# Will this change to a Trainium2 kernel pass its check?

The kernel runs 3 model parts in a row (gptneo, difft, gpt2xl) on the 8 cores of one Trainium2 chip. It is written with Tile and Bass and kept as a source tree under src/, which a build step joins into one file. The check builds it, runs it in the instruction-level simulator with the race detector on, and compares the outputs with a reference. The source before the change passes.

## The change

~~~diff
--- a/src/common/norm.py
+++ b/src/common/norm.py
@@ -17,11 +17,11 @@
     k1 = full + bool(rest) if k1 is None else k1
     return [(128, slice(k0, min(k1, full)))] + ([(rest, slice(full, full + 1))] if rest and k1 > full else [])
 def rsqrt_of(ctx, sums, count, eps, n):
-    v = ctx.small.tile([128, n], F32, name="var", tag="var")
+    v = ctx.small.tile([128, n], F32, name="var", tag="var", bufs=2)
     ctx.nc.vector.tensor_scalar(out=v[:], in0=sums, scalar1=1.0 / count, scalar2=eps, op0=ALU.mult, op1=ALU.add)
     return rsqrt(ctx, v[:])
 def mean_of(ctx, x16, count, n, plus=None):
-    mean = ctx.small.tile([128, n], F32, name="mean", tag="mean")
+    mean = ctx.small.tile([128, n], F32, name="mean", tag="mean", bufs=2)
     sums = column_sums(ctx, x16, count, n)
     if plus is None:
         ctx.nc.vector.tensor_scalar_mul(out=mean[:], in0=sums, scalar1=1.0 / count)
@@ -53,7 +53,7 @@
         out.send(piece)
 def mean_f32(ctx, out, x, count, n):
     nc = ctx.nc
-    total = ctx.small.tile([128, n], F32, name="block_sum", tag="block_sum")
+    total = ctx.small.tile([128, n], F32, name="block_sum", tag="block_sum", bufs=2)
     nc.vector.tensor_reduce(out=total[:], in_=x.rearrange("p k n -> p n k"), axis=AXIS.X, op=ALU.add)
     bank = ctx.mm("st")[:, 0:n]
     nc.tensor.matmul(bank, lhsT=ctx.arena["c.ones"][:], rhs=total[:], start=True, stop=True)
--- a/src/common/rsqrt.py
+++ b/src/common/rsqrt.py
@@ -4,8 +4,8 @@
 STEPS = ((0.703952253, 0.703952253 * 2.38924456), (0.5, 1.5))
 def rsqrt(ctx, v, name="rsqrt"):
     nc, (p, n) = ctx.nc, v.shape
-    y = ctx.small.tile([128, n], F32, name=name, tag=name)[0:p, :]
-    t = ctx.small.tile([128, n], F32, name=name + "_t", tag=name + "_t")[0:p, :]
+    y = ctx.small.tile([128, n], F32, name=name, tag=name, bufs=2)[0:p, :]
+    t = ctx.small.tile([128, n], F32, name=name + "_t", tag=name + "_t", bufs=2)[0:p, :]
     bits = t.bitcast(mybir.dt.int32)
     nc.vector.tensor_scalar(out=bits, in0=v.bitcast(mybir.dt.int32), scalar1=1, scalar2=None, op0=ALU.logical_shift_right)
     nc.vector.tensor_scalar(out=y.bitcast(mybir.dt.int32), in0=bits, scalar1=-1, scalar2=MAGIC, op0=ALU.mult, op1=ALU.add)
--- a/src/difft/attn.py
+++ b/src/difft/attn.py
@@ -2,7 +2,7 @@
 from src.common.norm import rsqrt_of
 from src.common.softmax import add_mask, exp_rows, pipeline
 from src.common.transpose import turn
-from src.common.types import ACTF, ALU, BF16, F32
+from src.common.types import ACTF, ALU, BF16
 from src.difft.config import CHUNKS, E, EPS, OUT_SCALE, VE, tokens
 def attention(ctx, c):
     nc, a = ctx.nc, ctx.arena
@@ -29,7 +29,7 @@
         keys, m = u[1] + 1, ctx.mm()[:, 0:VE]
         for j in range(keys):
             nc.tensor.matmul(m, lhsT=turned[u][:, j, :], rhs=v[:, j, :], start=j == 0, stop=j == keys - 1)
-        sq, total = ctx.work.tile([128, VE], F32, name="mix_sq", tag="mix_sq"), ctx.tiny("mix_ss")
+        sq, total = ctx.work.tile([128, VE], BF16, name="mix_sq", tag="mix_sq", bufs=1), ctx.tiny("mix_ss")
         nc.scalar.activation(out=sq[:], in_=m, func=ACTF.Square, accum_out=total[:])
         r = rsqrt_of(ctx, total[:], VE, EPS, 1)
         nc.vector.tensor_scalar_mul(out=r, in0=r, scalar1=OUT_SCALE)
--- a/src/difft/config.py
+++ b/src/difft/config.py
@@ -9,8 +9,8 @@
     return OWN * len(CHUNKS[c])
 def first_slot(c):
     return OWN if c == "a" else 0
-_AT = {"a": dict(rd0="d.fa", h01="g.db", o1="d.fa", dn1="d.qb", mid1="d.fa", h0="g.ub", qkv="g.ub", att="g.db", o="g.db", mid="g.db", up="d.fa", dn="d.fa", fin="d.qb", out="d.ab"),
-       "b": dict(rd0="d.ub", h01="d.qb", o1="x.a", dn1="x.f", mid1="d.ub", h0="d.fa", qkv="d.qb", att="d.ab", o="d.ab", mid="x.a", up="d.ub", dn="d.db", fin="x.f", out="end")}
+_AT = {"a": dict(rd0="d.fa", h01="g.db", o1="d.fa", dn1="d.qb", mid1="d.fa", h0="g.ub", qkv="g.ub", att="g.db", o="g.db", mid="g.db", up="d.fa", dn="d.fa", fin="d.qb", out="d.ub", out1="d.db"),
+       "b": dict(rd0="d.ub", h01="d.qb", o1="x.a", dn1="x.f", mid1="d.ub", h0="d.fa", qkv="d.qb", att="d.ab", o="d.ab", mid="x.a", up="d.ub", dn="d.db", fin="x.f", out="end", out1="end")}
 def _per_chunk(name, size, first, last):
     return {f"d.{name}.{c}": (size(c), _AT[c].get(first, first), _AT[c].get(last, last)) for c in CHUNKS}
 BUFFERS = {
@@ -41,7 +41,7 @@
     **_per_chunk("sd", lambda c: KD * tokens(c) * 2, "rd0", "dn1"),
     **_per_chunk("rd", lambda c: KD * tokens(c) * 2, "rd0", "fin"),
     **_per_chunk("y", lambda c: KD * slots(c) * 2, "fin", "end"),
-    **_per_chunk("nat", lambda c: D * 2, "fin", "out"),
+    **_per_chunk("nat", lambda c: D * 2, "out", "out1"),
 }
 EXCHANGES = {}
 for _c in CHUNKS:
--- a/src/difft/ffn.py
+++ b/src/difft/ffn.py
@@ -9,7 +9,7 @@
     def done(m, bank):
         f, is_up = m
         if not is_up:
-            gates[f] = ctx.work.tile([128, 512], F32, name="silu", tag="silu")
+            gates[f] = ctx.work.tile([128, 384], F32, name="silu", tag="silu")
             ctx.nc.scalar.activation(out=gates[f][:, 0:n], in_=bank, func=ACTF.Silu)
         else:
             ctx.nc.vector.tensor_tensor(out=hid[:, f, :], in0=bank, in1=gates[f][:, 0:n], op=ALU.mult)
--- a/src/difft/qkv.py
+++ b/src/difft/qkv.py
@@ -8,8 +8,8 @@
     view = bank.rearrange("p (h two a) -> p h two a", h=4, two=2)
     cos = trig[:, 0, g, :].unsqueeze(1).unsqueeze(1).broadcast_to([128, 4, 2, 48])
     sin = trig[:, 1, g, :].unsqueeze(1).broadcast_to([128, 4, 48])
-    by_cos = ctx.work.tile([128, 4, 2, 48], F32, name="by_cos", tag="by_cos")
-    by_sin = ctx.work.tile([128, 4, 2, 48], F32, name="by_sin", tag="by_sin")
+    by_cos = ctx.work.tile([128, 4, 2, 48], F32, name="by_cos", tag="by_cos", bufs=1)
+    by_sin = ctx.work.tile([128, 4, 2, 48], F32, name="by_sin", tag="by_sin", bufs=1)
     out = ctx.work.tile([128, 4, 2, 48], BF16, name="turned", tag="turned")
     nc.vector.tensor_tensor(out=by_cos[:], in0=view, in1=cos, op=ALU.mult)
     nc.vector.tensor_tensor(out=by_sin[:, :, 0, :], in0=view[:, :, 1, :], in1=sin, op=ALU.mult)
--- a/src/gpt2xl/config.py
+++ b/src/gpt2xl/config.py
@@ -14,17 +14,17 @@
     "x.cols": (91 * 4, "g.qa", "end"),
     "x.cols.rows": (256, "load", "g.qa"),
     "x.mask": (4, "load", "x.a"),
-    "x.raw": (RAW * STAGE * 512, "g.db", "d.ab"),
-    "x.kT": (2 * B * PITCH * 2, "d.fa", "x.a"),
+    "x.raw": (RAW * STAGE * 512, "g.ob", "g.ob"),
+    "x.kT": (2 * B * PITCH * 2, "g.ob", "x.a"),
     "x.v": (B * 256 * 2, "d.ab", "x.a"),
-    "x.qz": (6 * ZPITCH * 2, "d.fa", "x.a"),
+    "x.qz": (6 * ZPITCH * 2, "d.ab", "x.a"),
     "x.x3": (SLOTS * 2, "d.qb", "x.a"),
     "x.hs": (SLOTS * 2, "d.qb", "x.a"),
     "x.h": (8 * SLOTS * 2, "d.qb", "x.a"),
     "x.x3b": (SLOTS * 4, "d.qb", "d.ub"),
     "x.mean": (OWN * 4, "d.qb", "d.ub"),
-    "x.qT": (2 * B * 4, "x.a", "x.a"),
-    "x.vT": (2 * B * 4, "x.a", "x.a"),
+    "x.qT": (2 * B * 4, "d.ab", "x.a"),
+    "x.vT": (2 * B * 4, "d.ab", "x.a"),
     "x.mixT": (2 * B * 2, "x.a", "x.a"),
     "x.so": (8 * SLOTS * 2, "x.a", "d.ub"),
     "x.ro": (8 * SLOTS * 2, "x.a", "d.ub"),
--- a/src/gpt2xl/load.py
+++ b/src/gpt2xl/load.py
@@ -37,18 +37,17 @@
     for n, raw in enumerate(ctx.x_raw):
         _past(ctx, raw, "gpt2xl_k_past", n * STAGE)
 def keys(ctx):
-    nc, arena = ctx.nc, ctx.arena
-    kT = arena.new("x.kT", [128, 2, B, PITCH], BF16)
-    nc.gpsimd.memset(arena.new("x.qz", [128, 2, 3, ZPITCH], BF16)[:], 0.0)
+    kT = ctx.arena.new("x.kT", [128, 2, B, PITCH], BF16)
     for n, b in enumerate(range(0, B, STAGE)):
         raw = ctx.x_raw[n % RAW]
         for pair in range(2):
             bank = turn(ctx, [raw[:, j, 2 * pair : 2 * pair + 2, :].rearrange("p h e -> p (h e)") for j in range(STAGE)], 128, 128)
-            evac(ctx, kT[:, pair, b : b + STAGE, 0:PAST], bank)
+            evac(ctx, kT[:, pair, b : b + STAGE, 0:PAST], bank, on="act")
             if pair and b + RAW * STAGE < B:
                 _past(ctx, raw, "gpt2xl_k_past", b + RAW * STAGE)
             yield True
 def values(ctx):
+    ctx.nc.gpsimd.memset(ctx.arena.new("x.qz", [128, 2, 3, ZPITCH], BF16)[:], 0.0)
     ctx.xv = []
     for b in range(0, B, STAGE):
         ctx.xv.append(ctx.arena.piece("x.v", b * 512, [128, STAGE, 4, 64], BF16))
--- a/src/gptneo/config.py
+++ b/src/gptneo/config.py
@@ -7,8 +7,8 @@
     return 128 * len(CHUNKS[c])
 def slots(c):
     return OWN * len(CHUNKS[c])
-_AT = {"a": dict(o1="g.ob", dn1="g.ub", qkv="g.qa", att="g.qb", o="g.qb", mid="g.ob", up="g.fa", dn="g.fa", fin="g.ub", next="g.db", d_mid="g.db"),
-       "b": dict(o1="g.fa", dn1="d.fa", qkv="g.qb", att="g.ob", o="g.ob", mid="g.fa", up="g.ub", dn="g.db", fin="d.fa", next="d.qb", d_mid="x.a")}
+_AT = {"a": dict(sum="g.fa", o1="g.ob", dn1="g.ub", qkv="g.qa", att="g.qb", o="g.qb", mid="g.ob", up="g.fa", dn="g.fa", fin="g.ub", out="d.ub", out1="d.db"),
+       "b": dict(sum="g.db", o1="g.fa", dn1="d.fa", qkv="g.qb", att="g.ob", o="g.ob", mid="g.fa", up="g.ub", dn="g.db", fin="d.fa", out="d.ub", out1="d.db")}
 def _per_chunk(name, size, first, last):
     return {f"g.{name}.{c}": (size(c), _AT[c].get(first, first), _AT[c].get(last, last)) for c in CHUNKS}
 BUFFERS = {
@@ -41,8 +41,8 @@
     **_per_chunk("hid", lambda c: KF * tokens(c) * 2, "up", "dn"),
     **_per_chunk("sd", lambda c: KD * tokens(c) * 2, "dn", "dn1"),
     **_per_chunk("rd", lambda c: KD * tokens(c) * 2, "dn", "fin"),
-    **_per_chunk("y", lambda c: KD * slots(c) * 2, "fin", "d_mid"),
-    **_per_chunk("nat", lambda c: D * 2, "fin", "next"),
+    **_per_chunk("y", lambda c: KD * slots(c) * 2, "sum", "out"),
+    **_per_chunk("nat", lambda c: D * 2, "out", "out1"),
 }
 EXCHANGES = {}
 for _c in CHUNKS:
--- a/src/gptneo/finish.py
+++ b/src/gptneo/finish.py
@@ -3,13 +3,14 @@
 from src.common.types import BF16
 from src.difft import config as difft
 from src.gptneo.config import CHUNKS, D, KD, OWN, slots
+def sums(ctx, c):
+    yield from ctx.ex[f"g.d.{c}"].sums(ctx.arena.new(f"g.y.{c}", [128, KD, slots(c)], BF16))
 def finish(ctx, c):
-    a, nc, n = ctx.arena, ctx.nc, slots(c)
-    y = a.new(f"g.y.{c}", [128, KD, n], BF16)
+    a, nc, y = ctx.arena, ctx.nc, ctx.arena[f"g.y.{c}"]
     first, m = difft.first_slot(c), difft.slots(c)
-    yield from ctx.ex[f"g.d.{c}"].sums(y)
     nc.vector.tensor_add(out=y[:], in0=y[:], in1=a[f"g.x1.{c}"][:])
     yield from norm(ctx, ctx.ex[f"d.h0.{c}"], y[:, 0 : difft.KD, first : first + m], difft.D, m, difft.EPS, ctx.d("g_a"))
-    yield True
-    yield from output.own_tokens(ctx, 0, y, D, CHUNKS[c], OWN, a.new(f"g.nat.{c}", [n, D], BF16))
+def out(ctx, c):
+    a = ctx.arena
+    yield from output.own_tokens(ctx, 0, a[f"g.y.{c}"], D, CHUNKS[c], OWN, a.new(f"g.nat.{c}", [slots(c), D], BF16))
 
--- a/src/schedule.py
+++ b/src/schedule.py
@@ -28,33 +28,32 @@
 def g_qb(c):
     weave(g_qkv.qkv(c, "b"), (chain(g_attn.attention(c, "a"), g_oproj.project(c, "a")), 1, 1))
 def g_ob(c):
-    weave(g_attn.attention(c, "b"), (g_oproj.middle(c, "a"), 3, 1.5))
+    x_load.first_keys(c)
+    weave(g_attn.attention(c, "b"), (x_load.keys(c), 2, 0.7), (g_oproj.middle(c, "a"), 3, 1.5))
     run(g_oproj.project(c, "b"))
 def g_fa(c):
-    weave(chain(g_ffn.up(c, "a"), g_ffn.down(c, "a")), (g_oproj.middle(c, "b"), 6, 2.5))
+    weave(chain(g_ffn.up(c, "a"), g_ffn.down(c, "a")), (g_oproj.middle(c, "b"), 6, 2.5), (g_finish.sums(c, "a"), 23, 4))
 def g_ub(c):
     d_load.weights1(c)
-    weave(g_ffn.up(c, "b"), (g_finish.finish(c, "a"), 2, 1), (d_qkv.qkv(c, "a"), 11, 1.5))
+    weave(g_ffn.up(c, "b"), (g_finish.finish(c, "a"), 4, 1), (d_qkv.qkv(c, "a"), 11, 1.5))
 def g_db(c):
     d_load.weights2(c)
-    x_load.first_keys(c)
-    weave(g_ffn.down(c, "b"), (chain(d_attn.attention(c, "a"), d_oproj.project(c, "a")), 1, 1.2), (d_oproj.middle(c, "a"), 13, 1))
+    weave(g_ffn.down(c, "b"), (chain(d_attn.attention(c, "a"), d_oproj.project(c, "a")), 1, 1.2), (g_finish.sums(c, "b"), 7, 4), (d_oproj.middle(c, "a"), 14, 1))
 def d_fa(c):
-    keys = c.keys = x_load.keys(c)
-    weave(chain(part(keys, 6), d_ffn.up(c, "a"), d_ffn.down(c, "a")), (g_finish.finish(c, "b"), 1, 1.5))
+    weave(chain(d_ffn.up(c, "a"), d_ffn.down(c, "a")), (g_finish.finish(c, "b"), 1, 3))
 def d_qb(c):
-    weave(d_qkv.qkv(c, "b"), (chain(d_finish.finish(c, "a"), x_qkv.first_norm(c), d_finish.out(c, "a")), 3, 1.5))
+    weave(d_qkv.qkv(c, "b"), (chain(d_finish.finish(c, "a"), x_qkv.first_norm(c)), 5, 1.5))
 def d_ab(c):
     x_load.weights1(c)
     x_load.values(c)
-    weave(d_attn.attention(c, "b"), (c.keys, 1, 1))
+    weave(d_attn.attention(c, "b"), (x_qkv.qkv(c), 1, 0.6))
     run(d_oproj.project(c, "b"))
 def x_a(c):
-    weave(chain(x_qkv.qkv(c), x_attn.attention(c), x_oproj.project(c)), (d_oproj.middle(c, "b"), 9, 3))
+    weave(chain(x_attn.attention(c), x_oproj.project(c)), (d_oproj.middle(c, "b"), 4, 3))
 def d_ub(c):
     x_load.weights2(c)
     x_load.weights3(c)
-    weave(d_ffn.up(c, "b"), (x_oproj.middle(c), 3, 2))
+    weave(d_ffn.up(c, "b"), (x_oproj.middle(c), 3, 2), (chain(g_finish.out(c, "a"), g_finish.out(c, "b"), d_finish.out(c, "a")), 2, 0.7))
 def d_db(c):
     run(d_ffn.down(c, "b"))
 def x_f(c):
~~~

## Review

The diff moves first and last stages of arena entries such as x.raw, x.kT, x.qz, x.qT and g.nat. What buffers stand beside them in src/gpt2xl/config.py, and do x.qz, x.qT and x.vT begin at the stage in which they are now first used?

~~~text
$ cat -n src/gpt2xl/config.py | sed -n '1,70p'
1	B, D, E, PAST, HID, QKV = 48, 1600, 64, 128, 800, 256
2	KD, KF = -(-D // 128), -(-HID // 128)
3	EPS, SCALE = 1e-5, 0.125
4	KEYS, PITCH = PAST + 1, PAST + 2
5	GROUP, ZPITCH = 16, 16 * 34
6	STAGE, RAW = 8, 2
7	OWN, OWNERS = 8, 6
8	SLOTS = KD * OWN
9	BUFFERS = {
10	    "x.wqkv": (KD * 3 * QKV * 2, "d.ab", "x.a"),
11	    "x.wo": (2 * D * 2, "d.ab", "x.a"),
12	    "x.wup": (KD * HID * 2, "d.ub", "x.f"),
13	    "x.wdn": (KF * D * 2, "d.ub", "x.f"),
14	    "x.cols": (91 * 4, "g.qa", "end"),
15	    "x.cols.rows": (256, "load", "g.qa"),
16	    "x.mask": (4, "load", "x.a"),
17	    "x.raw": (RAW * STAGE * 512, "g.db", "d.ab"),
18	    "x.kT": (2 * B * PITCH * 2, "d.fa", "x.a"),
19	    "x.v": (B * 256 * 2, "d.ab", "x.a"),
20	    "x.qz": (6 * ZPITCH * 2, "d.fa", "x.a"),
21	    "x.x3": (SLOTS * 2, "d.qb", "x.a"),
22	    "x.hs": (SLOTS * 2, "d.qb", "x.a"),
23	    "x.h": (8 * SLOTS * 2, "d.qb", "x.a"),
24	    "x.x3b": (SLOTS * 4, "d.qb", "d.ub"),
25	    "x.mean": (OWN * 4, "d.qb", "d.ub"),
26	    "x.qT": (2 * B * 4, "x.a", "x.a"),
27	    "x.vT": (2 * B * 4, "x.a", "x.a"),
28	    "x.mixT": (2 * B * 2, "x.a", "x.a"),
29	    "x.so": (8 * SLOTS * 2, "x.a", "d.ub"),
30	    "x.ro": (8 * SLOTS * 2, "x.a", "d.ub"),
31	    "x.yo": (SLOTS * 2, "d.ub", "d.ub"),
32	    "x.x1": (SLOTS * 4, "d.ub", "end"),
33	    "x.hs2": (SLOTS * 2, "d.ub", "x.f"),
34	    "x.h2": (8 * SLOTS * 2, "d.ub", "x.f"),
35	    "x.hid": (KF * B * 2, "x.f", "x.f"),
36	    "x.sd": (8 * SLOTS * 2, "d.db", "end"),
37	    "x.rd": (8 * SLOTS * 2, "d.db", "end"),
38	    "x.y": (SLOTS * 2, "end", "end"),
39	    "x.rows": (D * 2, "end", "end"),
40	    "x.all": (8 * D * 2, "end", "end"),
41	}
42	EXCHANGES = {
43	    "x.h0": ("tokens", "x.hs", "x.h", KD, OWN, 1),
44	    "x.o": ("sums", "x.so", "x.ro", KD, OWN, 1),
45	    "x.h1": ("tokens", "x.hs2", "x.h2", KD, OWN, 1),
46	    "x.d": ("sums", "x.sd", "x.rd", KD, OWN, 1),
47	}
48	_ALL = ("core_a", "core_b", "hbm")
49	SHARDS = {"gpt2xl_w_up": (None, _ALL), "gpt2xl_b_up": (_ALL,), "gpt2xl_w_down": (_ALL, None)}
~~~

src/gpt2xl/config.py shows x.qz, x.qT and x.vT now begin at d.ab in the diff, the stage where x_qkv.qkv moves; x.v and x.wqkv begin there as well. How does the arena place entries, and what does it do on overlap or early request? The diff uses ctx.arena, so src/common/arena.py is likely its source.

~~~text
$ cat -n src/common/arena.py | sed -n '1,80p'
1	import random
2	from src.common.types import size_of
3	LINE = 64
4	def _place(names, spans):
5	    placed, offsets = [], {}
6	    for name in names:
7	        size, lo, hi = spans[name]
8	        spot = 0
9	        for start, end in sorted((o, o + n) for o, n, a, b in placed if a <= hi and lo <= b):
10	            if spot + size <= start:
11	                break
12	            spot = max(spot, end)
13	        placed.append((spot, size, lo, hi))
14	        offsets[name] = spot
15	    return offsets, max(o + n for o, n, _, _ in placed)
16	def pack(buffers, order, tries=60):
17	    at, spans = {s: n for n, s in enumerate(order)}, {}
18	    for name, (size, first, last) in buffers.items():
19	        spans[name] = (-(-size // LINE) * LINE, at[first], at[last])
20	        assert at[first] <= at[last], name
21	    need = max(sum(n for n, lo, hi in spans.values() if lo <= s <= hi) for s in range(len(order)))
22	    draw, names = random.Random(1), sorted(spans, key=lambda b: (-spans[b][0], b))
23	    best = _place(names, spans)
24	    for _ in range(tries):
25	        if best[1] > need:
26	            noise = {b: spans[b][0] * (spans[b][2] - spans[b][1] + 1) ** draw.uniform(0, 1) * draw.uniform(0.5, 1.5) for b in names}
27	            best = min(best, _place(sorted(names, key=lambda b: -noise[b]), spans), key=lambda r: r[1])
28	    return best
29	class Arena:
30	    def __init__(self, pool, buffers, order):
31	        self.pool, self.buffers, self.tiles = pool, buffers, {}
32	        self.offsets, self.used = pack(buffers, order)
33	    def new(self, name, shape, dtype):
34	        free = size_of(dtype)
35	        for n in shape[1:]:
36	            free *= n
37	        assert free <= self.buffers[name][0], (name, free, self.buffers[name])
38	        assert name not in self.tiles, name
39	        self.tiles[name] = self.pool.tile(list(shape), dtype, name=name.replace(".", "_"), offset=self.offsets[name])
40	        return self.tiles[name]
41	    def piece(self, name, at, shape, dtype):
42	        free = size_of(dtype)
43	        for n in shape[1:]:
44	            free *= n
45	        assert at + free <= self.buffers[name][0], (name, at, free)
46	        key = f"{name}.{at}"
47	        self.tiles[key] = self.pool.tile(list(shape), dtype, name=key.replace(".", "_"), offset=self.offsets[name] + at)
48	        return self.tiles[key]
49	    def __getitem__(self, name):
50	        return self.tiles[name]
~~~

The entries of src/gpt2xl/config.py set the stage ranges, while the uses set the true lifetimes. Which tiles does x_qkv.qkv, now woven in d.ab by the diff, read and write, on which engines, and does it create x.mixT or any other entry before its stage? Its file is likely src/gpt2xl/qkv.py.

~~~text
$ cat -n src/gpt2xl/qkv.py | sed -n '1,70p'
1	from src.common.matmul import weights_still
2	from src.common.norm import blocks, mean_f32, mean_of, norm, spread
3	from src.common.types import ALU, BF16, F32
4	from src.gpt2xl.config import B, D, EPS, GROUP, KD, OWN, OWNERS, PAST, QKV, SCALE
5	def first_norm(ctx):
6	    a, nc, n = ctx.arena, ctx.nc, OWN
7	    x3, h = a.new("x.x3", [128, KD, n], BF16), ctx.ex["x.h0"]
8	    nc.gpsimd.memset(x3[:, KD - 1, :], 0.0)
9	    nc.gpsimd.memset(h.own(0)[:, KD - 1, :], 0.0)
10	    odd = a["d.y.a"][:].rearrange("p k (j two) -> p k j two", two=2)[:, :, :, 1]
11	    nc.vector.tensor_copy(out=x3[:, 0:12, :], in_=odd)
12	    nc.vector.tensor_copy(out=x3[0:64, 12, :], in_=odd[0:64, 0, :])
13	    yield from norm(ctx, h, x3, D, n, EPS, ctx.x("g_a"), ctx.x("b_a"), mean_of(ctx, x3, D, n))
14	    yield True
15	    x3b = a.new("x.x3b", [128, KD, n], F32)
16	    nc.vector.tensor_tensor(out=x3b[:], in0=x3[:], in1=spread(ctx.x("b_o"), n), op=ALU.add)
17	    mean_f32(ctx, a.new("x.mean", [128, n], F32)[:], x3b[:], D, n)
18	def sequences(gathered):
19	    rows = dict(blocks(D))
20	    return lambda k: gathered(k)[0 : rows[k], 0:OWNERS, :]
21	def qkv(ctx):
22	    a, nc = ctx.arena, ctx.nc
23	    qT, vT = a.new("x.qT", [128, 2, B], F32), a.new("x.vT", [128, 2, B], F32)
24	    kT, qz = a["x.kT"], a["x.qz"]
25	    def done(m, bank):
26	        what, pair = m
27	        bias = ctx.x(f"b_{what}", pair)
28	        if what == "q":
29	            nc.vector.tensor_scalar(out=qT[:, pair, :], in0=bank, scalar1=bias, scalar2=SCALE, op0=ALU.add, op1=ALU.mult)
30	            for half in range(2):
31	                spots = qz[64 * half : 64 * half + 64, pair, :, :].rearrange("p g (i w) -> p g i w", w=34)[:, :, :, half]
32	                nc.vector.tensor_copy(out=spots, in_=qT[64 * half : 64 * half + 64, pair, :].rearrange("p (g i) -> p g i", i=GROUP))
33	        elif what == "k":
34	            nc.vector.tensor_scalar(out=kT[:, pair, :, PAST], in0=bank, scalar1=bias, scalar2=None, op0=ALU.add)
35	        else:
36	            nc.vector.tensor_scalar(out=vT[:, pair, :], in0=bank, scalar1=bias, scalar2=None, op0=ALU.add)
37	    def weight(k, m):
38	        col = "qkv".index(m[0]) * QKV + m[1] * 128
39	        return ctx.xw["qkv"](k)[:, col : col + 128]
40	    yield from weights_still(ctx, [((what, pair), 128) for what in "qkv" for pair in range(2)], range(KD), weight, sequences(ctx.ex["x.h0"]), B, done)
~~~

The diff rewrites most stages of src/schedule.py. In which order do the stages follow each other, and where are weave, chain and part defined?

~~~text
$ cat -n src/schedule.py | sed -n '1,80p'
1	from src.common import consts
2	from src.common.order import chain, part, run, weave
3	from src.common.shared import open_exchange
4	from src.difft import attn as d_attn, ffn as d_ffn, finish as d_finish, load as d_load, oproj as d_oproj, qkv as d_qkv
5	from src.gpt2xl import attn as x_attn, ffn as x_ffn, load as x_load, oproj as x_oproj, qkv as x_qkv
6	from src.gptneo import attn as g_attn, ffn as g_ffn, finish as g_finish, load as g_load, oproj as g_oproj, qkv as g_qkv
7	def start(c):
8	    g_load.rows(c)
9	    consts.make(c)
10	    g_load.columns(c)
11	    g_load.more_columns(c)
12	    d_load.small(c)
13	    c.g1.turn()
14	    g_qkv.layer_norm(c)
15	    g_load.weights1(c)
16	    x_load.small(c)
17	    g_load.weights2(c)
18	def prepare(c):
19	    c.g.turn()
20	    yield True
21	    yield from g_load.residual(c)
22	    yield True
23	    d_load.work(c)
24	    yield True
25	    c.x.turn()
26	def g_qa(c):
27	    weave(g_qkv.qkv(c, "a"), (prepare(c), 4, 1))
28	def g_qb(c):
29	    weave(g_qkv.qkv(c, "b"), (chain(g_attn.attention(c, "a"), g_oproj.project(c, "a")), 1, 1))
30	def g_ob(c):
31	    weave(g_attn.attention(c, "b"), (g_oproj.middle(c, "a"), 3, 1.5))
32	    run(g_oproj.project(c, "b"))
33	def g_fa(c):
34	    weave(chain(g_ffn.up(c, "a"), g_ffn.down(c, "a")), (g_oproj.middle(c, "b"), 6, 2.5))
35	def g_ub(c):
36	    d_load.weights1(c)
37	    weave(g_ffn.up(c, "b"), (g_finish.finish(c, "a"), 2, 1), (d_qkv.qkv(c, "a"), 11, 1.5))
38	def g_db(c):
39	    d_load.weights2(c)
40	    x_load.first_keys(c)
41	    weave(g_ffn.down(c, "b"), (chain(d_attn.attention(c, "a"), d_oproj.project(c, "a")), 1, 1.2), (d_oproj.middle(c, "a"), 13, 1))
42	def d_fa(c):
43	    keys = c.keys = x_load.keys(c)
44	    weave(chain(part(keys, 6), d_ffn.up(c, "a"), d_ffn.down(c, "a")), (g_finish.finish(c, "b"), 1, 1.5))
45	def d_qb(c):
46	    weave(d_qkv.qkv(c, "b"), (chain(d_finish.finish(c, "a"), x_qkv.first_norm(c), d_finish.out(c, "a")), 3, 1.5))
47	def d_ab(c):
48	    x_load.weights1(c)
49	    x_load.values(c)
50	    weave(d_attn.attention(c, "b"), (c.keys, 1, 1))
51	    run(d_oproj.project(c, "b"))
52	def x_a(c):
53	    weave(chain(x_qkv.qkv(c), x_attn.attention(c), x_oproj.project(c)), (d_oproj.middle(c, "b"), 9, 3))
54	def d_ub(c):
55	    x_load.weights2(c)
56	    x_load.weights3(c)
57	    weave(d_ffn.up(c, "b"), (x_oproj.middle(c), 3, 2))
58	def d_db(c):
59	    run(d_ffn.down(c, "b"))
60	def x_f(c):
61	    weave(chain(x_ffn.up(c), x_ffn.down(c)), (d_finish.finish(c, "b"), 8, 4))
62	def end(c):
63	    run(d_finish.out(c, "b"), x_ffn.finish(c))
64	PHASES = [
65	    ("load", ("g.h0.a", "g.h0.b"), lambda c: start(c)),
66	    ("g.qa", (), lambda c: g_qa(c)),
67	    ("g.qb", ("g.o.a",), lambda c: g_qb(c)),
68	    ("g.ob", ("g.h1.a", "g.o.b"), lambda c: g_ob(c)),
69	    ("g.fa", ("g.h1.b", "g.d.a"), lambda c: g_fa(c)),
70	    ("g.ub", ("d.h0.a",), lambda c: g_ub(c)),
71	    ("g.db", ("g.d.b", "d.o.a", "d.h1.a"), lambda c: g_db(c)),
72	    ("d.fa", ("d.h0.b", "d.d.a"), lambda c: d_fa(c)),
73	    ("d.qb", ("x.h0",), lambda c: d_qb(c)),
74	    ("d.ab", ("d.o.b",), lambda c: d_ab(c)),
75	    ("x.a", ("d.h1.b", "x.o"), lambda c: x_a(c)),
76	    ("d.ub", ("x.h1", "d.d.b"), lambda c: d_ub(c)),
77	    ("d.db", ("x.d",), lambda c: d_db(c)),
78	    ("x.f", (), lambda c: x_f(c)),
79	    ("end", (), lambda c: end(c)),
80	]
~~~

src/schedule.py lists the phases from load to end, and x_qkv allocates x.qT and x.vT when woven into d.ab, matching the d.ab start in the diff. Arena.__init__ has pack set the offsets from the sizes and the declared phases, not from the uses. Which phases do the entries of src/difft/config.py, whose hunk changes nat and out, cover, and how many tokens does each chunk have for the 384 column silu tile?

~~~text
$ cat -n src/difft/config.py | sed -n '1,62p'
1	T, D, HID, E, VE = 512, 1536, 512, 96, 192
2	KD, KF = D // 128, HID // 128
3	EPS, SCALE, OUT_SCALE, LAM0 = 1e-5, 0.102062073, 0.4, 0.6
4	CHUNKS = {"a": (0,), "b": (1, 2, 3)}
5	OWN = 16
6	def tokens(c):
7	    return 128 * len(CHUNKS[c])
8	def slots(c):
9	    return OWN * len(CHUNKS[c])
10	def first_slot(c):
11	    return OWN if c == "a" else 0
12	_AT = {"a": dict(rd0="d.fa", h01="g.db", o1="d.fa", dn1="d.qb", mid1="d.fa", h0="g.ub", qkv="g.ub", att="g.db", o="g.db", mid="g.db", up="d.fa", dn="d.fa", fin="d.qb", out="d.ab"),
13	       "b": dict(rd0="d.ub", h01="d.qb", o1="x.a", dn1="x.f", mid1="d.ub", h0="d.fa", qkv="d.qb", att="d.ab", o="d.ab", mid="x.a", up="d.ub", dn="d.db", fin="x.f", out="end")}
14	def _per_chunk(name, size, first, last):
15	    return {f"d.{name}.{c}": (size(c), _AT[c].get(first, first), _AT[c].get(last, last)) for c in CHUNKS}
16	BUFFERS = {
17	    "d.wqkv": (KD * 576 * 2, "g.ub", "d.qb"),
18	    "d.wo": (2 * D * 2, "g.ub", "d.ab"),
19	    "d.wgu": (KD * 2 * HID * 2, "g.db", "d.ub"),
20	    "d.wdn": (KF * D * 2, "g.db", "d.db"),
21	    "d.cols": (24 * 4, "g.qa", "x.a"),
22	    "d.cols.rows": (256, "load", "g.qa"),
23	    "d.raw": (768 + 384, "load", "g.qa"),
24	    "d.trig": (4 * 2 * 48 * 2, "load", "d.qb"),
25	    "d.gh": (VE * 4, "g.qa", "d.ab"),
26	    "d.cut": (4, "g.qa", "d.ab"),
27	    "d.kT": (2 * T * 2, "g.ub", "d.ab"),
28	    "d.v": (4 * VE * 2, "g.ub", "d.ab"),
29	    **_per_chunk("h0s", lambda c: KD * slots(c) * 2, "h0", "h01"),
30	    **_per_chunk("h0", lambda c: KD * tokens(c) * 2, "h0", "qkv"),
31	    **_per_chunk("h0n", lambda c: KD * tokens(c) * 2, "qkv", "qkv"),
32	    **_per_chunk("qT", lambda c: 2 * tokens(c) * 2, "qkv", "att"),
33	    **_per_chunk("mixT", lambda c: 2 * tokens(c) * 2, "att", "o"),
34	    **_per_chunk("so", lambda c: KD * tokens(c) * 2, "o", "o1"),
35	    **_per_chunk("ro", lambda c: KD * tokens(c) * 2, "o", "mid"),
36	    **_per_chunk("yo", lambda c: KD * slots(c) * 2, "mid", "mid"),
37	    **_per_chunk("x1", lambda c: KD * slots(c) * 4, "mid", "fin"),
38	    **_per_chunk("hs", lambda c: KD * slots(c) * 2, "mid", "mid1"),
39	    **_per_chunk("hag", lambda c: KD * tokens(c) * 2, "mid", "up"),
40	    **_per_chunk("hid", lambda c: KF * tokens(c) * 2, "up", "dn"),
41	    **_per_chunk("sd", lambda c: KD * tokens(c) * 2, "rd0", "dn1"),
42	    **_per_chunk("rd", lambda c: KD * tokens(c) * 2, "rd0", "fin"),
43	    **_per_chunk("y", lambda c: KD * slots(c) * 2, "fin", "end"),
44	    **_per_chunk("nat", lambda c: D * 2, "fin", "out"),
45	}
46	EXCHANGES = {}
47	for _c in CHUNKS:
48	    EXCHANGES[f"d.h0.{_c}"] = ("tokens", f"d.h0s.{_c}", f"d.h0.{_c}", KD, slots(_c), 2)
49	    EXCHANGES[f"d.o.{_c}"] = ("sums", f"d.so.{_c}", f"d.ro.{_c}", KD, slots(_c), 2)
50	    EXCHANGES[f"d.h1.{_c}"] = ("tokens", f"d.hs.{_c}", f"d.hag.{_c}", KD, slots(_c), 2)
51	    EXCHANGES[f"d.d.{_c}"] = ("sums", f"d.sd.{_c}", f"d.rd.{_c}", KD, slots(_c), 2)
52	_ALL = ("core_a", "core_b", "hbm")
53	SHARDS = {
54	    **{f"difft_w_{n}": (None, _ALL) for n in ("q", "k", "v", "mgate", "mup")},
55	    "difft_w_o": (_ALL, None),
56	    "difft_w_mdown": (_ALL, None),
57	}
~~~

src/schedule.py imports weave, chain and run from src/common/order.py, and the diff adds sums with starts 23 and 7 plus rates. How does weave interpret the pair of numbers after a generator, and does it drain every side generator before it returns?

~~~text
$ cat -n src/common/order.py | sed -n '1,60p'
1	def run(*stages):
2	    for stage in stages:
3	        for _ in stage:
4	            pass
5	def weave(main, *sides):
6	    due = [float(start) for _, start, _ in sides]
7	    open_ = [True] * len(sides)
8	    for unit, _ in enumerate(main, 1):
9	        for n, (stage, _, every) in enumerate(sides):
10	            while open_[n] and unit >= due[n]:
11	                open_[n] = next(stage, None) is not None
12	                due[n] += every
13	    for n, (stage, _, _) in enumerate(sides):
14	        if open_[n]:
15	            run(stage)
16	def chain(*stages):
17	    for stage in stages:
18	        yield from stage
19	def part(stage, units):
20	    for _ in range(units):
21	        if next(stage, None) is None:
22	            return
23	        yield True
~~~

The diff cuts var, mean and block_sum to two buffers in src/common/norm.py, and the rsqrt tiles in src/common/rsqrt.py. Between the allocation of these tiles and their last reader, where does norm yield, so that a woven generator could take further slots of the same tag?

~~~text
$ cat -n src/common/norm.py | sed -n '1,70p'
1	from src.common.rsqrt import rsqrt
2	from src.common.types import ACTF, ALU, AXIS, BF16, F32
3	def blocks(count):
4	    return [(k, min(128, count - 128 * k)) for k in range(-(-count // 128))]
5	def spread(column, n):
6	    return column.unsqueeze(2).broadcast_to([column.shape[0], column.shape[1], n])
7	def over_blocks(row, k):
8	    return row.unsqueeze(1).broadcast_to([row.shape[0], k, row.shape[1]])
9	def column_sums(ctx, x, count, n):
10	    bank = ctx.mm("st")[:, 0:n]
11	    todo = blocks(count)
12	    for k, p in todo:
13	        ctx.nc.tensor.matmul(bank, lhsT=ctx.arena["c.ones16"][0:p, :], rhs=x[0:p, k, :], start=k == 0, stop=k == len(todo) - 1)
14	    return bank
15	def parts(count, k0=0, k1=None):
16	    full, rest = divmod(count, 128)
17	    k1 = full + bool(rest) if k1 is None else k1
18	    return [(128, slice(k0, min(k1, full)))] + ([(rest, slice(full, full + 1))] if rest and k1 > full else [])
19	def rsqrt_of(ctx, sums, count, eps, n):
20	    v = ctx.small.tile([128, n], F32, name="var", tag="var")
21	    ctx.nc.vector.tensor_scalar(out=v[:], in0=sums, scalar1=1.0 / count, scalar2=eps, op0=ALU.mult, op1=ALU.add)
22	    return rsqrt(ctx, v[:])
23	def mean_of(ctx, x16, count, n, plus=None):
24	    mean = ctx.small.tile([128, n], F32, name="mean", tag="mean")
25	    sums = column_sums(ctx, x16, count, n)
26	    if plus is None:
27	        ctx.nc.vector.tensor_scalar_mul(out=mean[:], in0=sums, scalar1=1.0 / count)
28	    else:
29	        ctx.nc.vector.scalar_tensor_tensor(out=mean[:], in0=sums, scalar=1.0 / count, in1=plus, op0=ALU.mult, op1=ALU.add)
30	    return mean
31	def norm(ctx, out, x, count, n, eps, gain, bias=None, mean=None):
32	    nc, k = ctx.nc, -(-count // 128)
33	    c = x
34	    if mean is not None:
35	        c = ctx.sums.tile([128, k, n], F32, name="centred", tag="centred")
36	        for p, ks in parts(count):
37	            nc.vector.tensor_tensor(out=c[0:p, ks, :], in0=x[0:p, ks, :], in1=over_blocks(mean[0:p, :], ks.stop - ks.start), op=ALU.subtract)
38	    sq = ctx.sums.tile([128, k, n], BF16, name="squares", tag="squares")
39	    for p, ks in parts(count):
40	        nc.scalar.activation(out=sq[0:p, ks, :], in_=c[0:p, ks, :], func=ACTF.Square)
41	    yield True
42	    r = rsqrt_of(ctx, column_sums(ctx, sq, count, n), count, eps, n)
43	    scaled = ctx.sums.tile([128, k, n], F32, name="scaled", tag="scaled")
44	    for piece in range(out.pieces):
45	        k0, k1 = out.span(piece)
46	        for p, ks in parts(count, k0, k1):
47	            own = out.own(piece)[0:p, ks.start - k0 : ks.stop - k0, :]
48	            part = scaled[0:p, ks, :]
49	            nc.vector.tensor_tensor(out=part, in0=c[0:p, ks, :], in1=over_blocks(r[0:p, :], ks.stop - ks.start), op=ALU.mult)
50	            nc.vector.tensor_tensor(out=own if bias is None else part, in0=part, in1=spread(gain[0:p, ks], n), op=ALU.mult)
51	            if bias is not None:
52	                nc.vector.tensor_tensor(out=own, in0=part, in1=spread(bias[0:p, ks], n), op=ALU.add)
53	        out.send(piece)
54	def mean_f32(ctx, out, x, count, n):
55	    nc = ctx.nc
56	    total = ctx.small.tile([128, n], F32, name="block_sum", tag="block_sum")
57	    nc.vector.tensor_reduce(out=total[:], in_=x.rearrange("p k n -> p n k"), axis=AXIS.X, op=ALU.add)
58	    bank = ctx.mm("st")[:, 0:n]
59	    nc.tensor.matmul(bank, lhsT=ctx.arena["c.ones"][:], rhs=total[:], start=True, stop=True)
60	    nc.vector.tensor_scalar_mul(out=out, in0=bank, scalar1=1.0 / count)
~~~

In norm.py, var, r and block_sum live within one stretch without a yield, while mean passes into norm and is read at lines 36-37, before the yield at 41. Weave drains all sides, and chunk a and b of difft have 128 and 384 tokens, so silu fits. src/schedule.py imports open_exchange from src/common/shared.py; what do sums and send there wait on?

~~~text
$ cat -n src/common/shared.py | sed -n '1,80p'
1	from src.common.types import BF16
2	def _tiles(ctx, name, shape, pieces):
3	    size = 2
4	    for s in shape:
5	        size *= s
6	    return [ctx.arena.piece(name, p * size, [128, *shape], BF16) for p in range(pieces)]
7	class Gathered:
8	    def __init__(self, ctx, send, recv, k, n, pieces):
9	        self.ctx, self.pieces, self.per, self.n = ctx, pieces, k // pieces, n
10	        self.mine = _tiles(ctx, send, (self.per, n), pieces)
11	        self.all = _tiles(ctx, recv, (8, self.per * n), pieces)
12	        self.exchange = ctx.mesh.open(recv, self.all)
13	    def own(self, p):
14	        return self.mine[p]
15	    def span(self, p):
16	        return p * self.per, (p + 1) * self.per
17	    def send(self, p):
18	        self.exchange.gather(p, self.mine[p][:].rearrange("p k n -> p (k n)"))
19	    def received(self, p):
20	        self.exchange.wait(self.ctx.nc.vector, p)
21	        return self.all[p][:].rearrange("p r (k n) -> p r k n", n=self.n)
22	    def __call__(self, k):
23	        self.exchange.wait(self.ctx.nc.tensor, k // self.per)
24	        return self.all[k // self.per][:].rearrange("p r (k n) -> p r k n", n=self.n)[:, :, k % self.per, :]
25	class Summed:
26	    def __init__(self, ctx, send, recv, k, n, pieces):
27	        self.ctx, self.pieces, self.per, self.n = ctx, pieces, k // pieces, n
28	        self.parts = _tiles(ctx, send, (8, self.per, n), pieces)
29	        self.all = _tiles(ctx, recv, (8, self.per * n), pieces)
30	        self.exchange = ctx.mesh.open(recv, self.all)
31	    def out(self, d):
32	        return self.parts[d // self.per][:, :, d % self.per, :]
33	    def filled(self, d):
34	        if d % self.per == self.per - 1:
35	            p = d // self.per
36	            self.exchange.scatter(p, self.parts[p][:].rearrange("p s d n -> p s (d n)"))
37	    def sums(self, y):
38	        for p in range(self.pieces):
39	            out = y[:, p * self.per : (p + 1) * self.per, :].rearrange("p k n -> p (k n)")
40	            self.exchange.wait(self.ctx.nc.vector, p)
41	            add, recv = self.ctx.nc.vector.tensor_add, self.all[p]
42	            add(out=recv[:, 0:4, :], in0=recv[:, 0:4, :], in1=recv[:, 4:8, :])
43	            add(out=recv[:, 0:2, :], in0=recv[:, 0:2, :], in1=recv[:, 2:4, :])
44	            add(out=out, in0=recv[:, 0, :], in1=recv[:, 1, :])
45	            if p < self.pieces - 1:
46	                yield True
47	KINDS = {"tokens": Gathered, "sums": Summed}
48	def open_exchange(ctx, name):
49	    kind, *plan = ctx.plans[name]
50	    ctx.ex[name] = KINDS[kind](ctx, *plan)
~~~

Summed.sums in shared.py waits on nc.vector per piece with a yield between pieces, and filled scatters a piece after its last block; semaphores were not shown there, they sit behind ctx.mesh.open. Where are the mesh, wait and scatter defined, and where are filled, own_tokens and mm called or set?

~~~text
$ grep -rnE 'class Mesh|class Exchange|def (open|wait|scatter|gather|mm|weights_still|turn|evac|tiny|own_tokens)\b|tile_pool|\.filled\(|\bsemaphore|mesh\.|KF =|KF,|tag="(mean|var|block_sum|silu|mix_sq|by_cos|by_sin)"|rsqrt\(ctx' src
src/gptneo/config.py:2:KD, KF = D // 128, HID // 128
src/gptneo/ffn.py:4:from src.gptneo.config import KD, KF, tokens
src/gptneo/ffn.py:7:    hid = ctx.arena.new(f"g.hid.{c}", [128, KF, n], BF16)
src/gptneo/ffn.py:16:        sums.filled(d)
src/gptneo/qkv.py:16:    nc.vector.tensor_scalar(out=xn[:], in0=x[:], scalar1=mv[:, 0:1], scalar2=rsqrt(ctx, var), op0=ALU.subtract, op1=ALU.mult)
src/gptneo/oproj.py:11:        sums.filled(d)
src/schedule.py:88:            ctx.mesh.next_phase()
src/schedule.py:89:        ctx.mesh.close()
src/common/transpose.py:1:def turn(ctx, blocks, rows, cols):
src/common/norm.py:20:    v = ctx.small.tile([128, n], F32, name="var", tag="var")
src/common/norm.py:22:    return rsqrt(ctx, v[:])
src/common/norm.py:24:    mean = ctx.small.tile([128, n], F32, name="mean", tag="mean")
src/common/norm.py:56:    total = ctx.small.tile([128, n], F32, name="block_sum", tag="block_sum")
src/common/ctx.py:12:    def open(self, stack, buffers, order, plans):
src/common/ctx.py:25:    def mm(self, kind="mm"):
src/common/ctx.py:29:    def tiny(self, name, cols=1):
src/common/output.py:4:def own_tokens(ctx, which, y, width, tiles, own, rows):
src/common/output.py:7:    exchange = ctx.mesh.open(f"rows_{which}_{tiles[0]}", [recv])
src/common/shared.py:12:        self.exchange = ctx.mesh.open(recv, self.all)
src/common/shared.py:30:        self.exchange = ctx.mesh.open(recv, self.all)
src/common/evac.py:2:def evac(ctx, out, in_, scale=None, bias=None, on=None):
src/common/vectors.py:19:    def turn(self):
src/common/matmul.py:2:def weights_still(ctx, outs, ks, weight, moving, n, done, kind="mm", lead=0, pieces=1):
src/common/exchange.py:5:class Exchange:
src/common/exchange.py:8:        ctx = mesh.ctx
src/common/exchange.py:10:        with mesh.section(f"open_{name}", [t[:] for t in tiles]):
src/common/exchange.py:11:            signal = ctx.nc.gpsimd.remote_sem_update_broadcast(self.ready, mesh.signalled, release=[t[:] for t in tiles], bir_kernel_barrier=GROUPS if mesh.first else None)
src/common/exchange.py:13:        mesh.signals += signal.ins.local_sem_inc()
src/common/exchange.py:14:        mesh.first = False
src/common/exchange.py:17:        mesh.retire()
src/common/exchange.py:18:        arrived = mesh.ctx.tc.alloc_semaphore(f"got_{self.name}_{piece}", fresh=True)
src/common/exchange.py:19:        slot = mesh.slot()
src/common/exchange.py:20:        local = mesh.sent[slot]
src/common/exchange.py:21:        with mesh.section(f"send_{self.name}_{piece}", [tile[:], send]):
src/common/exchange.py:23:                mesh.ctx.nc.gpsimd.wait_ge(self.ready, self.all_ready)
src/common/exchange.py:24:            go = mesh.ctx.nc.gpsimd.remote_dma_broadcast_einops(tile[:], send, arrived, local, **pattern)
src/common/exchange.py:26:        mesh.counts[slot] += go.ins.local_sem_inc()
src/common/exchange.py:27:        mesh.flying.append((mesh.phase, f"{self.name}_{piece}", slot, mesh.counts[slot], send))
src/common/exchange.py:28:    def scatter(self, piece, send):
src/common/exchange.py:30:    def gather(self, piece, send):
(59 lines in all)
~~~

The grep showed that Exchange lies in src/common/exchange.py, and that own_tokens in src/common/output.py opens an exchange itself; the diff moves three own_tokens calls into d.ub. How are ready, sent and arrived semaphores chosen, counted and retired per phase, and what does the gpsimd wait order?

~~~text
$ cat -n src/common/exchange.py | sed -n '1,80p'
1	from contextlib import contextmanager
2	from src.common.types import GROUPS
3	RING = 8
4	IN_FLIGHT = 2
5	class Exchange:
6	    def __init__(self, mesh, name, tiles):
7	        self.mesh, self.name, self.tiles, self.waited, self.arrived = mesh, name, tiles, False, {}
8	        ctx = mesh.ctx
9	        self.ready = ctx.tc.alloc_semaphore(f"ready_{name}", fresh=True)
10	        with mesh.section(f"open_{name}", [t[:] for t in tiles]):
11	            signal = ctx.nc.gpsimd.remote_sem_update_broadcast(self.ready, mesh.signalled, release=[t[:] for t in tiles], bir_kernel_barrier=GROUPS if mesh.first else None)
12	        self.all_ready = signal.ins.remote_sem_inc()
13	        mesh.signals += signal.ins.local_sem_inc()
14	        mesh.first = False
15	    def _send(self, piece, send, **pattern):
16	        mesh, tile = self.mesh, self.tiles[piece]
17	        mesh.retire()
18	        arrived = mesh.ctx.tc.alloc_semaphore(f"got_{self.name}_{piece}", fresh=True)
19	        slot = mesh.slot()
20	        local = mesh.sent[slot]
21	        with mesh.section(f"send_{self.name}_{piece}", [tile[:], send]):
22	            if not self.waited:
23	                mesh.ctx.nc.gpsimd.wait_ge(self.ready, self.all_ready)
24	            go = mesh.ctx.nc.gpsimd.remote_dma_broadcast_einops(tile[:], send, arrived, local, **pattern)
25	        self.waited, self.arrived[piece] = True, (arrived, go.ins.remote_sem_inc())
26	        mesh.counts[slot] += go.ins.local_sem_inc()
27	        mesh.flying.append((mesh.phase, f"{self.name}_{piece}", slot, mesh.counts[slot], send))
28	    def scatter(self, piece, send):
29	        self._send(piece, send, rearrange="R p S f -> S p R f")
30	    def gather(self, piece, send):
31	        self._send(piece, send, repeat="R p f -> S p R f")
32	    def gather_rows(self, piece, send):
33	        self._send(piece, send, repeat="R p f -> S R p f")
34	    def wait(self, engine, piece):
35	        if piece in self.arrived:
36	            (sem, count), tile = self.arrived.pop(piece), self.tiles[piece][:]
37	            self.mesh.await_(engine, f"{self.name}_{piece}", sem, count, tile)
38	class Mesh:
39	    def __init__(self, ctx):
40	        self.ctx, self.first, self.count, self.phase, self.flying = ctx, True, 0, 0, []
41	        self.signals, self.signalled = 0, ctx.tc.alloc_semaphore("signalled")
42	        self.ring = [ctx.tc.alloc_semaphore(f"step_{i}") for i in range(RING)]
43	        self.sent, self.counts, self.sends = [ctx.tc.alloc_semaphore(f"sent_{i}") for i in range(RING)], [0] * RING, 0
44	    def _step(self):
45	        self.count += 1
46	        return self.ring[self.count % RING]
47	    def slot(self):
48	        self.sends += 1
49	        while any(f[2] == self.sends % RING for f in self.flying):
50	            self.retire(len(self.flying) - 1)
51	        return self.sends % RING
52	    @contextmanager
53	    def section(self, name, tensors):
54	        step = self._step()
55	        with self.ctx.tc.tile_critical(name=name, done={(step, 1): tensors}):
56	            yield
57	            self.ctx.nc.gpsimd.nop().then_inc(step, 1)
58	    def await_(self, engine, name, sem, count, tensor):
59	        step = self._step()
60	        with self.ctx.tc.tile_critical(name=f"wait_{name}", done={(step, 1): [tensor]}):
61	            engine.clobber_nop([engine.lower_ap(tensor)])
62	            engine.wait_ge(sem, count).then_inc(step, 1)
63	    def retire(self, keep=IN_FLIGHT):
64	        while self.flying and (len(self.flying) > keep or self.flying[0][0] < self.phase):
65	            _, name, slot, count, send = self.flying.pop(0)
66	            self.await_(self.ctx.nc.gpsimd, f"sent_{name}", self.sent[slot], count, send)
67	    def next_phase(self):
68	        self.retire(len(self.flying))
69	        self.phase += 1
70	    def close(self):
71	        self.retire(0)
72	        with self.section("close", []):
73	            self.ctx.nc.gpsimd.wait_ge(self.signalled, self.signals)
74	    def open(self, name, tiles):
75	        return Exchange(self, name.replace(".", "_"), tiles)
~~~

In exchange.py arrived and ready semaphores are fresh, but wait emits nothing if the piece has not been sent yet (line 35). So sums starting at unit 23 in g.fa or unit 7 in g.db is safe just if down has already scattered that piece. The diff names g_ffn.down: how do its loop, the gptneo sizes and the g.d piece count set that?

~~~text
$ grep -rnE '^[A-Z, ]+ = [0-9]|CHUNKS = |KD, KF|"g\.d\.|EXCHANGES\[|weights_still|def (up|down|project|middle|done)|filled|sums|lead|pieces|range\(K' src/gptneo
src/gptneo/config.py:1:T, D, HEADS, E, HID = 640, 2048, 2, 128, 1024
src/gptneo/config.py:2:KD, KF = D // 128, HID // 128
src/gptneo/config.py:3:EPS, SCALE = 1e-5, 0.0884
src/gptneo/config.py:4:CHUNKS = {"a": (0, 1), "b": (2, 3, 4)}
src/gptneo/config.py:5:OWN = 16
src/gptneo/config.py:49:    EXCHANGES[f"g.h0.{_c}"] = ("tokens", f"g.h0s.{_c}", f"g.h0.{_c}", KD, slots(_c), 2)
src/gptneo/config.py:50:    EXCHANGES[f"g.o.{_c}"] = ("sums", f"g.so.{_c}", f"g.ro.{_c}", KD, slots(_c), 2)
src/gptneo/config.py:51:    EXCHANGES[f"g.h1.{_c}"] = ("tokens", f"g.hs.{_c}", f"g.hag.{_c}", KD, slots(_c), 2)
src/gptneo/config.py:52:    EXCHANGES[f"g.d.{_c}"] = ("sums", f"g.sd.{_c}", f"g.rd.{_c}", KD, slots(_c), 4)
src/gptneo/finish.py:10:    yield from ctx.ex[f"g.d.{c}"].sums(y)
src/gptneo/ffn.py:2:from src.common.matmul import weights_still
src/gptneo/ffn.py:4:from src.gptneo.config import KD, KF, tokens
src/gptneo/ffn.py:5:def up(ctx, c):
src/gptneo/ffn.py:8:    def done(f, bank):
src/gptneo/ffn.py:10:    yield from weights_still(ctx, [(f, 128) for f in range(KF)], range(KD), lambda k, f: ctx.gw["up"](k)[:, f * 128 : (f + 1) * 128], ctx.ex[f"g.h1.{c}"], n, done, lead=3, pieces=2)
src/gptneo/ffn.py:11:def down(ctx, c):
src/gptneo/ffn.py:13:    sums = ctx.ex[f"g.d.{c}"]
src/gptneo/ffn.py:14:    def done(d, bank):
src/gptneo/ffn.py:15:        evac(ctx, sums.out(d), bank.rearrange("p (s n) -> p s n", s=8))
src/gptneo/ffn.py:16:        sums.filled(d)
src/gptneo/ffn.py:17:    yield from weights_still(ctx, [(d, 128) for d in range(KD)], range(KF), lambda k, d: ctx.gw["dn"](k)[:, d * 128 : (d + 1) * 128], lambda k: hid[:, k, :], n, done)
src/gptneo/qkv.py:2:from src.common.matmul import weights_still
src/gptneo/qkv.py:21:            k, part = 8 * piece, ctx.sums.tile([128, 8, n], F32, name="ln_part", tag="centred")
src/gptneo/qkv.py:32:    def done(m, bank):
src/gptneo/qkv.py:45:    yield from weights_still(ctx, outs, range(KD), lambda k, m: ctx.gw[m[0]](k)[:, m[1] * E : (m[1] + 1) * E], ctx.ex[f"g.h0.{c}"], n, done, lead=2, pieces=2)
src/gptneo/oproj.py:2:from src.common.matmul import weights_still
src/gptneo/oproj.py:6:def project(ctx, c):
src/gptneo/oproj.py:8:    sums, mixT = ctx.ex[f"g.o.{c}"], a[f"g.mixT.{c}"]
src/gptneo/oproj.py:9:    def done(d, bank):
src/gptneo/oproj.py:10:        evac(ctx, sums.out(d).rearrange("p s (g i) -> p g s i", g=g), bank.rearrange("p (g s i) -> p g s i", g=g, s=8))
src/gptneo/oproj.py:11:        sums.filled(d)
src/gptneo/oproj.py:12:    yield from weights_still(ctx, [(d, 128) for d in range(KD)], range(HEADS), lambda h, d: ctx.gw["o"](h)[:, d * 128 : (d + 1) * 128], lambda h: mixT[:, h, :], n, done)
src/gptneo/oproj.py:13:def middle(ctx, c):
src/gptneo/oproj.py:16:    yield from ctx.ex[f"g.o.{c}"].sums(y)
~~~

The send-before-wait question needs the yields of the matmul driver that the grep placed at src/common/matmul.py line 2. After how many yields does each output block reach done, given lead, pieces and the banks it holds?

~~~text
$ cat -n src/common/matmul.py | sed -n '1,60p'
1	UNIT = 8
2	def weights_still(ctx, outs, ks, weight, moving, n, done, kind="mm", lead=0, pieces=1):
3	    count, ks = 0, list(ks)
4	    cut = len(ks) // pieces
5	    groups = [outs[:lead]] * bool(lead) + [[o] for o in outs[lead:]]
6	    for group in groups:
7	        banks = [ctx.mm(kind) for _ in group]
8	        for piece in range(pieces if len(group) > 1 else 1):
9	            part = ks[piece * cut : (piece + 1) * cut] if len(group) > 1 else ks
10	            for (m, rows), bank in zip(group, banks):
11	                for k in part:
12	                    ctx.nc.tensor.matmul(bank[0:rows, 0:n], lhsT=weight(k, m), rhs=moving(k), start=k == ks[0], stop=k == ks[-1])
13	                    count += 1
14	                    if k != ks[-1] and count % UNIT == 0:
15	                        yield True
16	                if part[-1] == ks[-1]:
17	                    done(m, bank[0:rows, 0:n])
18	                    if count % UNIT == 0:
19	                        yield True
20	def tokens_still(ctx, tokens, rows, ks, cols, weight, done):
21	    banks = {c: ctx.mm(kind) for c, _, kind in cols}
22	    for i, k in enumerate(ks):
23	        for c, width, _ in cols:
24	            ctx.nc.tensor.matmul(banks[c][0:rows, 0:width], lhsT=tokens(k), rhs=weight(k, c), start=i == 0, stop=i == len(ks) - 1)
25	        if i % 4 == 3 and i < len(ks) - 1:
26	            yield True
27	    for c, width, _ in cols:
28	        done(c, banks[c][0:rows, 0:width])
29	    yield True
~~~

weights_still yields every 8 matmuls, after done when a block ends there. With KF 8, down yields once per block; with KD 16 and HID 1024, up yields 16 times. In g.fa pieces are scattered by units 20, 24, 28, 32. Not read: PSUM pool sizes, pool capacity, src/common/output.py, src/difft/finish.py and the rest of src/difft/attn.py. Does the changed kernel pass the check?

## Verdict

1. The change moves x keys to g.ob, x_qkv to d.ab, the g.d sums into g.fa and g.db, and three output passes to d.ub; it cuts pool buffers.
2. Sums before send weighs most: exchange.py:35 emits no wait for an unsent piece. In g.fa, pieces 0 to 3 are scattered by units 20, 24, 28, 32; sums takes them at 23, 27, 31 and the drain (order.py:13-15). In g.db they are scattered by 4, 8, 12, 16 and taken at 7, 11, 15 and the drain. Each wait is emitted: closed.
3. Shared bytes: qkv.py:23 allocates x.qT and x.vT, now in d.ab. Their ranges start there, so arena.py:9 keeps them off d.wo, which ends at d.ab (difft/config.py:18). x.qz starts in d.ab too; keys drain in g.ob; g.y reaches d.ub: closed.
4. Two buffers: var, r and block_sum cross no yield in norm.py; mean is last read before line 41. Chunk b of difft has 384 tokens, which fits silu: closed for these.
5. x.h0 goes out in d.qb, before the tensor wait in d.ab: closed.
6. Open: banks that x_qkv and attention hold together across yields, arena capacity, the place where d.nat is allocated, and other uses of F32 in difft/attn.py. Pool cuts likely pay for the longer x.kT range; these weigh less.

Forecast: passes.

## The check

~~~text
tile_stack_gptneo_difft_gpt2xl.py: 38 modules, 1347 lines
Relative error of output 0 in the simulator: 4.760e-03
Relative error of output 1 in the simulator: 6.751e-03
Relative error of output 2 in the simulator: 8.003e-03
1 passed
~~~

## What the pass rests on

The changed kernel passed; worked out from matmul.py, the sums in g.fa and g.db follow their sends, and exchange.py:35 emits no wait otherwise. How does the library treat a tensor given to release= at opening, as on exchange.py:11, and what does it say of a read before any acquire or write?

~~~text
$ grep -rnE 'release=|released|uninitialized|never written|potentially conflicting|def remote_sem_update_broadcast|def clobber_nop|unwritten' lib/concourse
(library or docs, not printed)
~~~

The grep did not show what release= at opening does to a later read; it points to a simulator check for uninitialised reads in lib/concourse/timeline_sim.py line 176. What does release= mean to Tile for a tensor that is read before data arrives?

~~~text
$ grep -rnE 'def tile_critical|release|uninitialized|never been written|without a writer|no writer' lib/concourse/tile.py
(library or docs, not printed)
~~~

The grep led to remote_sem_update in lib/concourse/tile.py (lines 1224-1232), whose release= names buffers that the signalled core will write; those lines did not show whether Tile refuses a read before arrival. The question for this run is whether the start of 23 units in g.fa guards the reads of g.rd.a, when 19 puts each look at a piece one unit before its scatter.

The start of g_finish.sums(c, "a") at unit 23 lets g_ffn.down scatter each piece of g.d.a before Exchange.wait looks for it in arrived. The pieces are scattered at units 20, 24, 28 and 32. A start of 19 takes them at 19, 23, 27 and 31, so exchange.py:35 emits no wait for them. The simulator should likely report a bad read, since those bytes were last written through an older tensor or not at all.

~~~diff
--- a/src/schedule.py
+++ b/src/schedule.py
@@ -32,7 +32,7 @@
     weave(g_attn.attention(c, "b"), (x_load.keys(c), 2, 0.7), (g_oproj.middle(c, "a"), 3, 1.5))
     run(g_oproj.project(c, "b"))
 def g_fa(c):
-    weave(chain(g_ffn.up(c, "a"), g_ffn.down(c, "a")), (g_oproj.middle(c, "b"), 6, 2.5), (g_finish.sums(c, "a"), 23, 4))
+    weave(chain(g_ffn.up(c, "a"), g_ffn.down(c, "a")), (g_oproj.middle(c, "b"), 6, 2.5), (g_finish.sums(c, "a"), 19, 4))
 def g_ub(c):
     d_load.weights1(c)
     weave(g_ffn.up(c, "b"), (g_finish.finish(c, "a"), 4, 1), (d_qkv.qkv(c, "a"), 11, 1.5))
~~~

A bad read is likely: the first vector tensor_add of Summed.sums reads g.rd.a in g.fa with no wait emitted at exchange.py:35, and the message likely says uninitialized or potentially conflicting; a data race with the peer's write is the less likely outcome.

~~~text
tile_stack_gptneo_difft_gpt2xl.py: 38 modules, 1347 lines
E   concourse.bass_interp.WorkerFailure: Worker process crashed during simulation: 1 (exit code 1), 2 (exit code 1), 3 (exit code 1), 4 (exit code 1), 5 (exit code 1), 6 (exit code 1), 7 (exit code 1), 8 (exit code 1)
E   Worker 1 raised RuntimeError: Attempt to read data for sbuf tensor g_rd_a_0_1362 (id: 156) accessed memory that's potentially conflicting with
E     - x_raw_0_873 (debug: Some(OpDebugInfo(OpDebugInfoData { op_name: None, tensorizer_id: None, filename: Some("tile_stack_gptneo_difft_gpt2xl.py"), lineno: Some(59), bass_funcname: Some("common_arena__Arena.piece"), kernel_name: Some("test_tile_stack_gptneo_difft_gpt2xl:timed_kernel"), 
E    [len(self.mem_ids) = 402]
E   caused by RuntimeError: in instruction I-1662: OpDebugInfo(OpDebugInfoData { op_name: None, tensorizer_id: None, filename: Some("tile_stack_gptneo_difft_gpt2xl.py"), lineno: Some(279), bass_funcname: Some("common_shared__Summed.sums"), kernel_name: Some("test_tile_stack_gptneo_difft_gpt2xl:timed_kernel"), 
E   (The other workers' errors are in this exception's `raised`, and on stderr.)
1 failed
~~~

## Why

In src/common/exchange.py, Exchange.wait emits a wait only for a piece that _send has already entered in arrived. In g.fa, g_ffn.down scatters the four pieces of g.d.a at units 20, 24, 28 and 32; with the start at 23, Summed.sums looks for them at 23, 27, 31 and in the drain, so each vector wait is emitted, and the check passed. With only that start moved to 19, each look comes one unit before its scatter, and worker 1 failed in Summed.sums on a read of g_rd_a_0, potentially conflicting with x_raw_0. The runs do not isolate pieces 1 to 3, the same order for g.d.b in g.db, the arena ranges or the smaller pools. In these runs, looking for the pieces of g.d.a after their scatters held, and looking one unit before failed.

Read before the verdict: src/gpt2xl/config.py:1-70, src/common/arena.py:1-80, src/gpt2xl/qkv.py:1-70, src/schedule.py:1-80, src/difft/config.py:1-62, src/common/order.py:1-60, src/common/norm.py:1-70, src/common/shared.py:1-80, src/common/exchange.py:1-80, src/common/matmul.py:1-60.
